# Will this change to a Trainium2 kernel pass its check?

The kernel runs 4 model parts in a row (deberta, fastc, griffin, zamba) on the 8 cores of one Trainium2 chip. It is written with Tile and Bass and kept as a source tree under src/, which a build step joins into one file. The check builds it, runs it in the instruction-level simulator with the race detector on, and compares the outputs with a reference. The source before the change passes.

## The change

~~~diff
--- a/src/common/consts.py
+++ b/src/common/consts.py
@@ -2,7 +2,7 @@
 from src.common.kit import ALU, BF, F32
 EPS = (1e-5, 1e-6)
 def spans(first, last):
-    return [Span("ident", 256, first, last), Span("ident32", 512, first, last), Span("ones", 256, first, last), Span("neghalf", 4, first, last), Span("ones8", 512, first, last)] + [Span(f"eps{e}", 4, first, last) for e in EPS]
+    return [Span("ident", 256, first, last), Span("ident32", 512, first, last), Span("ones", 256, first, last), Span("neghalf", 4, first, last), Span("ones8", 512, first, last), Span("tick", 64, first, last, copies=2)] + [Span(f"eps{e}", 4, first, last) for e in EPS]
 def diagonal(nc, tile, base=0):
     nc.gpsimd.memset(tile, 1.0)
     nc.gpsimd.affine_select(out=tile, in_=tile, pattern=[[-1, tile.shape[-1]]], compare_op=ALU.is_equal, fill=0.0, base=base, channel_multiplier=1)
--- a/src/common/exchange.py
+++ b/src/common/exchange.py
@@ -2,7 +2,7 @@
 from concourse.libnrt import PhysicalAddress, get_dma_mask_from_physical, logical_to_physical_core_id
 CORES = 8
 GROUPS = [list(range(CORES))]
-ROOT_ENGINES = 2
+ROOT_ENGINES = 4
 def route_to_root(arm):
     rank = arm.logical % CORES
     root = logical_to_physical_core_id(arm.logical - rank, arm.node_id_4, trn_type="TRN2")
--- a/src/common/mlp.py
+++ b/src/common/mlp.py
@@ -22,7 +22,7 @@
 def activate(k, b, hT, banks, c):
     n = hT.shape[2]
     ps, act = banks.take([128, CHUNK], F32), k.sb("mlp_act", [128, CHUNK], BF)
-    add_row(k, ps[:n], b.up_row[:, c * CHUNK : (c + 1) * CHUNK], start=True)
+    add_row(k, ps[:n], b.up_row(c), start=True)
     for kt in range(b.n_k):
         k.nc.tensor.matmul(ps[:n], lhsT=hT[:, kt, :], rhs=b.up(kt, c), start=False, stop=kt == b.n_k - 1)
     k.nc.scalar.activation(out=act[:n], in_=ps[:n], func=b.func)
--- a/src/common/rms.py
+++ b/src/common/rms.py
@@ -17,8 +17,8 @@
     n = every.shape[1]
     ps = k.ps(bank, [128, n], F32)
     k.nc.tensor.matmul(ps[:], lhsT=k["ones8"][:], rhs=every[:], start=True, stop=True)
-    root, rb = k.sb(f"{prefix}_rms", [128, n], F32), k.sb(f"{prefix}_rb", [128, n], F32)
-    k.nc.scalar.activation(out=root[:], in_=ps[:], func=AF.Sqrt, bias=k[f"eps{eps}"][:], scale=1.0 / count)
-    k.nc.vector.reciprocal(out=rb[:], in_=root[:])
+    log, rb = k.sb(f"{prefix}_rms", [128, n], F32), k.sb(f"{prefix}_rb", [128, n], F32)
+    k.nc.scalar.activation(out=log[:], in_=ps[:], func=AF.Ln, bias=k[f"eps{eps}"][:], scale=1.0 / count)
+    k.nc.scalar.activation(out=rb[:], in_=log[:], func=AF.Exp, scale=-0.5)
     return rb
 
--- a/src/common/softmax.py
+++ b/src/common/softmax.py
@@ -13,8 +13,8 @@
 class Unit:
     def __init__(self, q, key, bias, pT, qt, on_act, then=None):
         self.q, self.key, self.bias, self.pT, self.qt, self.on_act, self.then = q, key, bias, pT, qt, on_act, then
-def run(k, units, sc, tr):
-    n = len(units)
+def run(k, units, sc, tr, jobs=(), per_step=0):
+    n, jobs = len(units), list(jobs)
     raw, p = {}, {}
     for i in range(-1, n + 2):
         if i + 1 < n:
@@ -27,10 +27,13 @@
             turn(k, tr, p.pop(i - 2)[0], units[i - 2])
             if units[i - 2].then:
                 units[i - 2].then()
+        for job in jobs[:per_step]:
+            job()
+        del jobs[:per_step]
 def scores(k, banks, u):
-    ps = banks.take([128, 1024], F32)
+    ps, q, key = banks.take([128, 1024], F32), u.q(), u.key()
     for lo, hi in ((0, 512), (512, KEYS)):
-        k.nc.tensor.matmul(ps[:, lo:hi], lhsT=u.q, rhs=u.key[:, lo:hi], start=True, stop=True)
+        k.nc.tensor.matmul(ps[:, lo:hi], lhsT=q, rhs=key[:, lo:hi], start=True, stop=True)
     return ps[:, :KEYS]
 def weigh(k, s, bias):
     top, p, total = k.sb("sm_max", [128, 1], F32), k.sb("sm_p", [128, KEYS], BF), k.sb("sm_sum", [128, 1], F32)
@@ -38,9 +41,8 @@
         k.nc.vector.reduce_max(out=top[:], in_=s, axis=mybir.AxisListType.X, negate=True)
     else:
         raw, s = s, k.sb("sm_s", [128, KEYS], F32)[:]
-        k.nc.vector.tensor_tensor_reduce(out=s, in0=raw, in1=bias, scale=1.0, scalar=-HUGE, op0=ALU.add, op1=ALU.max, accum_out=top[:])
-        k.nc.vector.tensor_scalar(out=top[:], in0=top[:], scalar1=-1.0, scalar2=None, op0=ALU.mult)
-    k.nc.scalar.activation(out=p[:], in_=s, func=AF.Exp, bias=top[:], scale=1.0, accum_out=total[:])
+        k.nc.vector.tensor_tensor_reduce(out=s, in0=raw, in1=bias, scale=1.0, scalar=HUGE, op0=ALU.add, op1=ALU.min, accum_out=top[:])
+    k.nc.scalar.activation(out=p[:], in_=s, func=AF.Exp, bias=top[:], scale=1.0 if bias is None else -1.0, accum_out=total[:])
     return p, total
 def scale(k, p, total):
     k.nc.vector.reciprocal(out=total[:], in_=total[:])
--- a/src/common/stream.py
+++ b/src/common/stream.py
@@ -3,6 +3,9 @@
 SEMAPHORES = 14
 PIECE_BYTES = 2048
 DMA_DONE = 16
+class Gate:
+    def __init__(self, name):
+        self.name = name
 class Load:
     def __init__(self, name, shape, pieces):
         self.name, self.shape, self.nbytes = name, shape, 2
@@ -20,7 +23,7 @@
     def __init__(self, kit, loads, base=0):
         self.kit, self.base, self.loads, self.tiles = kit, base, loads, {}
         self.sems = [kit.tc.alloc_semaphore(f"ring{i}") for i in range(SEMAPHORES)]
-        self.held, self.head, self.begun = [], 0, 0
+        self.held, self.head, self.begun, self.turn = [], 0, 0, 0
     def room(self, nbytes):
         off = self.head if self.head + nbytes <= RING_BYTES else 0
         clear = all(off + nbytes <= o or o + n <= off for _, o, n in self.held)
@@ -28,10 +31,13 @@
     def issue(self, count=1):
         k = self.kit
         for load in self.loads[self.begun : self.begun + count]:
+            if isinstance(load, Gate):
+                return
             off = self.room(load.nbytes)
             if off is None:
                 return
-            sem = self.sems[self.begun % SEMAPHORES]
+            sem = self.sems[self.turn % SEMAPHORES]
+            self.turn += 1
             tile = k.arena.at("w_" + load.name, self.base + off, load.shape, BF)
             with k.tc.tile_critical(name="load_" + load.name, done={(sem, DMA_DONE * len(load.pieces)): [tile]}):
                 for where, src in load.pieces:
@@ -40,6 +46,14 @@
             self.held.append((load.name, off, load.nbytes))
             self.head = off + -(-load.nbytes // 32) * 32
             self.begun += 1
+    def after(self, name, arrived):
+        if isinstance(self.loads[self.begun], Gate) and self.loads[self.begun].name == name:
+            tick = self.kit.sb("tick", [1, 16], arrived.dtype)
+            self.kit.nc.sync.dma_start(out=tick[:, : arrived.shape[-1]], in_=arrived)
+            self.begun += 1
+            self.issue(len(self.loads))
+        else:
+            self.loads = [x for x in self.loads if not (isinstance(x, Gate) and x.name == name)]
     def get(self, name):
         return self.tiles[name]
     def release(self, *names):
--- a/src/common/vectors.py
+++ b/src/common/vectors.py
@@ -1,19 +1,32 @@
 from src.common.arena import Span
+from src.common.kit import F32
 ROWS = 96
 def spans(prefix, sizes, first, last):
     return [Span(f"{prefix}_{name}", 2 * n, first, last) for name, n in sizes.items()]
-def spread(k, prefix, names, queue, rows=ROWS):
-    for name, v in names.items():
-        queue.dma_start(out=k.sb(f"{prefix}_{name}", [rows, v.shape[0]])[:], in_=v.partition_broadcast(rows))
-def lay(k, prefix, names, queue):
-    n = next(iter(names.values())).shape[0]
-    tile = k.sb(f"{prefix}_rows1", [1, len(names), n])
-    for i, (name, v) in enumerate(names.items()):
-        queue.dma_start(out=tile[:, i, :], in_=v.unsqueeze(0))
-        k.t[f"{prefix}_{name}"] = tile[:, i, :]
+def spread(k, name, row, bank):
+    n = row.shape[1]
+    ps, tile = k.ps(bank, [128, -(-n // 512) * 512], F32), k.sb(name, [ROWS, n])
+    add_row(k, ps[:ROWS, :n], row, start=True, stop=True)
+    k.nc.scalar.copy(out=tile[:], in_=ps[:ROWS, :n])
+def lay(k, prefix, groups, queue):
+    n = next(iter(groups[0].values())).shape[0]
+    tile = k.sb(f"{prefix}_rows1", [128, max(len(g) for g in groups), n])
+    for q, names in enumerate(groups):
+        for i, (name, v) in enumerate(names.items()):
+            k.t[f"{prefix}_{name}"] = row = tile[32 * q : 32 * q + 1, i, :]
+            queue.dma_start(out=row, in_=v.unsqueeze(0))
+def lay_long(k, name, v, per, queue):
+    tile = k.sb(name, [128, per])
+    for q in range(v.shape[0] // per):
+        queue.dma_start(out=tile[32 * q : 32 * q + 1, :], in_=v[q * per : (q + 1) * per].unsqueeze(0))
+    def piece(c):
+        q, at = divmod(c * 512, per)
+        return tile[32 * q : 32 * q + 1, at : at + 512]
+    return piece
 def add_row(k, ps, row, start=False, stop=False):
     n, width = ps.shape
+    p = row.start_partition()
     for lo in range(0, width, 512):
         hi = min(width, lo + 512)
-        k.nc.tensor.matmul(ps[:, lo:hi], lhsT=k["ones"][:1, :n], rhs=row[:, lo:hi], start=start, stop=stop)
+        k.nc.tensor.matmul(ps[:, lo:hi], lhsT=k["ones"][p : p + 1, :n], rhs=row[:, lo:hi], start=start, stop=stop)
 
--- a/src/deberta/attention.py
+++ b/src/deberta/attention.py
@@ -1,29 +1,31 @@
 from src.common import softmax
 from src.common.arena import Banks
-from src.common.kit import BF, F32
+from src.common.kit import ALU, BF, F32
+from src.deberta import qkv
 from src.deberta.config import HPC, OWN, Q, TOKENS
 PER_HEAD = Q // softmax.QT
 def run(k):
-    mx, out = Banks(k, [6, 7]), k.sb("d_mix", [128, 2, 2, Q])
+    mx, out = Banks(k, [7]), k.sb("d_mix", [128, 2, 2, Q])
+    jobs = qkv.rest(k, 6)
     k.nc.vector.memset(out[64:128, 1], 0.0)
     k.open(k.sb("d_mixr", [128, 2, 8, OWN])[:])
     sums = {}
     def mix(h, pT):
         at = 64 * (h % 2)
         ps = sums[h // 2] = sums.get(h // 2) or mx.take([128, Q], F32)
-        softmax.mix(k, ps[at : at + 64], lambda kt: k["d_va"][:, kt, h, :], pT)
+        softmax.mix(k, ps[at : at + 64], lambda kt: k["d_va"][:, kt, h * 64 : h * 64 + 64], pT)
         if h > 0:
             n = 128 if h == 1 else 64
-            k.nc.vector.tensor_copy(out=out[:n, h // 2, 0, ::-1], in_=ps[:n])
-            k.nc.scalar.copy(out=out[:n, h // 2, 1, ::-1], in_=ps[:n])
-    units = []
-    for h in range(HPC):
-        at, pT = 64 * (h % 2), k.sb("sm_pT", [128, softmax.KT, Q], BF)
-        q, key = k[f"d_q{h // 2}"][at : at + 64], k[f"d_k{h // 2}"][at : at + 64]
-        for qt in range(PER_HEAD):
-            then = (lambda h=h, pT=pT: mix(h, pT)) if qt == PER_HEAD - 1 else None
-            tile = slice(qt * softmax.QT, (qt + 1) * softmax.QT)
-            units.append(softmax.Unit(q[:, tile], key, k["d_bias"][:, h, qt * softmax.QT : qt * softmax.QT + TOKENS], pT, qt, (h + qt) % 2 == 1, then))
-    softmax.run(k, units, Banks(k, [0, 2], 2), Banks(k, [4, 5]))
+            bias = k["d_cols_"].at(f"bv{h // 2}")[:n]
+            k.nc.vector.tensor_scalar(out=out[:n, h // 2, 0, ::-1], in0=ps[:n], scalar1=bias, scalar2=None, op0=ALU.add)
+            k.nc.scalar.add(out=out[:n, h // 2, 1, ::-1], in_=ps[:n], add=bias)
+    def unit(h, qt, pT):
+        at, tile = slice(64 * (h % 2), 64 * (h % 2) + 64), slice(qt * softmax.QT, (qt + 1) * softmax.QT)
+        bias = k["d_bias"][:, h, qt * softmax.QT : qt * softmax.QT + TOKENS]
+        then = (lambda: mix(h, pT)) if qt == PER_HEAD - 1 else None
+        return softmax.Unit(lambda: k[f"d_q{h // 2}"][at, tile], lambda: k[f"d_k{h // 2}"][at], bias, pT, qt, (h + qt) % 2 == 1, then)
+    turned = [k.sb("sm_pT", [128, softmax.KT, Q], BF) for _ in range(2)]
+    units = [unit(h, qt, turned[h % 2]) for h in range(HPC) for qt in range(PER_HEAD)]
+    softmax.run(k, units, Banks(k, [0, 2], 2), Banks(k, [4, 5]), jobs, 2)
     k.window.post(0, out[:].rearrange("p h u q -> p h (u q)"), rearrange="R p h (S t) -> S p h R t")
 
--- a/src/deberta/inputs.py
+++ b/src/deberta/inputs.py
@@ -2,7 +2,7 @@
 from src.common import vectors
 from src.common.arena import Banks
 from src.common.bundle import Bundle
-from src.common.kit import BF, ds
+from src.common.kit import ALU, BF, ds
 from src.deberta.config import D, FF, HPC, KD, OWN, POS, Q, TOKENS
 from src.deberta.plan import BAND, GAINS, ROWS, columns
 def bias_band(k, queue, band):
@@ -18,21 +18,18 @@
     rows = x.rearrange("(a p) f -> p a f", p=128)
     for a in range(0, KD, 2):
         nc.sync.dma_start(out=xs[:, a : a + 2, :], in_=rows[:, a : a + 2, :])
-    k.rank("sync")
     first, second, third = (Bundle(k, f"d_small{i}") for i in range(3))
     k.t["d_cols_"] = cols = columns(ins)
     cols.load(k, first)
-    vectors.spread(k, "d", {"bv": ins["deberta_b_v"]}, first, 128)
     first.start()
+    k.stream.issue(1)
     k.stream.issue(1)
     bias_band(k, second, k.sb("d_bias", [128, HPC, BAND]))
     second.start()
-    k.stream.issue(1)
     own = k.sb("d_xown", [OWN, D])
     third.dma_start(out=own[:], in_=x[ds(k.rank("sync") * OWN, OWN), :])
-    vectors.lay(k, "d", {n: ins["deberta_" + v] for n, v in ROWS.items()}, third)
-    vectors.spread(k, "d", {n: ins["deberta_" + v] for n, v in GAINS.items()}, third)
-    third.dma_start(out=k.sb("d_bup", [1, FF])[:], in_=ins["deberta_b_up"].unsqueeze(0))
+    vectors.lay(k, "d", [{n: ins["deberta_" + v] for n, v in group.items()} for group in (ROWS, GAINS)], third)
+    k.t["d_bups"] = vectors.lay_long(k, "d_bup", ins["deberta_b_up"], FF // 3, third)
     third.start()
     k.stream.issue(6)
 def turn_x(k):
@@ -49,4 +46,7 @@
             nc.vector.tensor_copy(out=xT[:, f, :], in_=ps[:])
         nc.vector.tensor_copy(out=xq[:, f, ::-1], in_=xT[:, f, ds(k.rank("vector") % 2 * Q, Q)])
     k["d_cols_"].build(k, 0)
+    band = k["d_bias"]
+    for h in range(HPC):
+        nc.vector.tensor_scalar(out=band[:, h, :], in0=band[:, h, :], scalar1=-1.0, scalar2=None, op0=ALU.mult)
 
--- a/src/deberta/mlp.py
+++ b/src/deberta/mlp.py
@@ -9,7 +9,7 @@
     ps = k.ps(0, [128, 1024], F32)
     def up(kt, c):
         return k.stream.get(f"d_up{c // 2}")[:, kt, c % 2 * CHUNK : (c % 2 + 1) * CHUNK]
-    block = Block(up, lambda m: k.stream.get(f"d_down{m // 8}")[:, m % 8, :], KD, KF, D, AF.Gelu_apprx_tanh, k["d_bup"], (k["d_ba"], k["d_bdown"]))
+    block = Block(up, lambda m: k.stream.get(f"d_down{m // 8}")[:, m % 8, :], KD, KF, D, AF.Gelu_apprx_tanh, k["d_bups"], (k["d_ba"], k["d_bdown"]))
     feed_forward(k, block, ps[:OWN], hT, hid, Banks(k, [2, 3, 6]), Banks(k, [4, 5]), between)
     k.stream.release(*(f"d_up{i}" for i in range(3)), *(f"d_down{i}" for i in range(3)))
     y = k.sb("d_y2", [OWN, D], F32)
--- a/src/deberta/output.py
+++ b/src/deberta/output.py
@@ -1,10 +1,13 @@
-from src.common import norms
+from src.common import norms, vectors
 from src.common.arena import Banks
 from src.common.kit import ALU, F32, ds
 from src.common.vectors import add_row
+from src.deberta.plan import GAINS
 from src.deberta.config import D, EPS, KD, OWN
 def run(k):
     nc, w = k.nc, k.stream.get("d_wo")
+    for name in GAINS:
+        vectors.spread(k, "d_" + name, k["d_" + name], 2)
     own = k.sb("d_mixo", [128, 2, 4, OWN])
     halves = k["d_mixr"][:].rearrange("p h (g u) t -> p h g (u t)", u=2)
     for h in range(2):
--- a/src/deberta/plan.py
+++ b/src/deberta/plan.py
@@ -8,20 +8,20 @@
 BAND = TOKENS + Q - 128
 def spans():
     out = [
-        Span("d_x", KD * D * 2, "d.in", "d.qkv"), Span("d_xT", KD * TOKENS * 2, "d.in", "d.qkv"), Span("d_xq", KD * Q * 2, "d.in", "d.qkv"),
+        Span("d_x", KD * D * 2, "d.in", "d.qkv"), Span("d_xT", KD * TOKENS * 2, "d.in", "d.attn"), Span("d_xq", KD * Q * 2, "d.in", "d.attn"),
         Span("d_xown", D * 2, "d.in", "d.out"),
         Span("d_kT", TOKENS * 2, "d.qkv", "d.attn", copies=2), Span("d_qT", Q * 2, "d.qkv", "d.attn", copies=2),
-        Span("d_va", 6 * WID * 2, "d.qkv", "d.attn"), Span("d_bias", HPC * BAND * 2, "d.in", "d.attn"), Span("d_bup", FF * 2, "d.in", "d.mlp"),
+        Span("d_va", 6 * WID * 2, "d.qkv", "d.attn"), Span("d_bias", HPC * BAND * 2, "d.in", "d.attn"), Span("d_bup", FF // 3 * 2, "d.in", "d.mlp"),
         Span("d_mix", 4 * Q * 2, "d.attn", "d.out"), Span("d_mixr", 16 * OWN * 2, "d.attn", "d.out"), Span("d_mixo", 8 * OWN * 2, "d.out", "d.out"),
         Span("d_y", D * 4, "d.out", "d.out"), Span("d_n", D * 2, "d.out", "d.mlp"), Span("d_hT", KD * 96 * 2, "d.out", "d.mlp"),
         Span("d_x1", D * 4, "d.out", "d.end"), Span("d_hid", KF * 96 * 2, "d.mlp", "d.mlp"),
         Span("d_y2", D * 4, "d.end", "d.end"), Span("d_n2", D * 4, "d.end", "d.end", copies=2), Span("y0", D * 2, "d.end", "f.ffn1"),
     ]
-    out += vectors.spans("d", {n: D for n in GAINS} | {"bv": WID, "rows1": len(ROWS) * D}, "d.in", "d.end")
-    out += Columns.spans("d_cols", 4 + 2 * KD, "d.in", "d.qkv", "d.mlp")
+    out += vectors.spans("d", {n: D for n in GAINS} | {"rows1": len(ROWS) * D}, "d.in", "d.end")
+    out += Columns.spans("d_cols", 6 + 2 * KD, "d.in", "d.qkv", "d.mlp")
     return out + softmax.spans("d.attn", "d.attn", Q) + norms.spans("d.out", "d.end")
 def columns(ins):
-    entries = [(f"{n}{i}", row(ins["deberta_b_" + n[1]][lo:hi])) for n in ("bq", "bk") for i, (lo, hi) in enumerate(((0, 128), (128, 192)))]
+    entries = [(f"{n}{i}", row(ins["deberta_b_" + n[1]][lo:hi])) for n in ("bq", "bk", "bv") for i, (lo, hi) in enumerate(((0, 128), (128, 192)))]
     entries += [("ga", rows_of(ins["deberta_g_a"])), ("ba", rows_of(ins["deberta_b_a"]))]
     return Columns("d_cols", entries)
 def loads(ins):
--- a/src/deberta/qkv.py
+++ b/src/deberta/qkv.py
@@ -3,35 +3,30 @@
 from src.common.matmul import accumulate
 from src.deberta.config import HPC, KD, Q, TOKENS, WID
 PARTS = ((0, 128), (128, 64))
-def keys(k, w, cols):
-    banks = Banks(k, [0, 1, 2, 3])
-    for i, (at, n) in enumerate(PARTS):
-        kT = k.sb("d_kT", [128, TOKENS])
-        k.t[f"d_k{i}"] = kT
-        for lo in (0, Q):
-            ps = banks.take([128, Q], F32)
-            accumulate(k.nc, ps[:n], [(w[:, f, WID + at : WID + at + n], k["d_xT"][:, f, lo : lo + Q]) for f in range(KD)])
-            k.nc.scalar.add(out=kT[:n, lo : lo + Q], in_=ps[:n], add=cols.at(f"bk{i}")[:n])
-def queries(k, w, cols):
-    banks = Banks(k, [4, 5])
-    for i, (at, n) in enumerate(PARTS):
-        qT = k.sb("d_qT", [128, Q])
-        k.t[f"d_q{i}"] = qT
-        ps = banks.take([128, Q], F32)
-        accumulate(k.nc, ps[:n], [(w[:, f, at : at + n], k["d_xq"][:, f, :]) for f in range(KD)])
-        k.nc.vector.tensor_scalar(out=qT[:n], in0=ps[:n], scalar1=cols.at(f"bq{i}")[:n], scalar2=0.125, op0=ALU.add, op1=ALU.mult)
-def values(k, w):
-    va = k.sb("d_va", [128, 6, WID])
-    banks = Banks(k, [6, 7])
-    for t in range(6):
-        ps = banks.take([128, WID], F32)
-        accumulate(k.nc, ps[:], [(k["d_xT"][:, f, t * 128 : (t + 1) * 128], w[:, f, 2 * WID : 3 * WID]) for f in range(KD)])
-        k.nc.vector.tensor_tensor(out=va[:, t, :], in0=ps[:], in1=k["d_bv"][:], op=ALU.add)
-    k.t["d_va"] = va[:].rearrange("p t (h e) -> p t h e", h=HPC)
-def run(k):
-    w, cols = k.stream.get("d_qkv"), k["d_cols_"]
-    keys(k, w, cols)
-    queries(k, w, cols)
-    values(k, w)
-    k.stream.release("d_qkv")
+def keys(k, i, lo, ps):
+    (at, n), w = PARTS[i], k.stream.get("d_qkv")
+    kT = k.t.setdefault(f"d_k{i}", None) or k.sb("d_kT", [128, TOKENS])
+    k.t[f"d_k{i}"] = kT
+    accumulate(k.nc, ps[:n], [(w[:, f, WID + at : WID + at + n], k["d_xT"][:, f, lo : lo + Q]) for f in range(KD)])
+    k.nc.scalar.add(out=kT[:n, lo : lo + Q], in_=ps[:n], add=k["d_cols_"].at(f"bk{i}")[:n])
+def queries(k, i, ps):
+    (at, n), w = PARTS[i], k.stream.get("d_qkv")
+    qT = k.t[f"d_q{i}"] = k.sb("d_qT", [128, Q])
+    accumulate(k.nc, ps[:n], [(w[:, f, at : at + n], k["d_xq"][:, f, :]) for f in range(KD)])
+    k.nc.vector.tensor_scalar(out=qT[:n], in0=ps[:n], scalar1=k["d_cols_"].at(f"bq{i}")[:n], scalar2=-0.125, op0=ALU.add, op1=ALU.mult)
+def values(k, t, ps):
+    w = k.stream.get("d_qkv")
+    accumulate(k.nc, ps[:, :WID], [(k["d_xT"][:, f, t * 128 : (t + 1) * 128], w[:, f, 2 * WID : 3 * WID]) for f in range(KD)])
+    k.nc.scalar.copy(out=k["d_va"][:, t, :], in_=ps[:, :WID])
+def first(k):
+    banks = Banks(k, [4, 5, 6])
+    for lo in (0, Q):
+        keys(k, 0, lo, banks.take([128, Q], F32))
+    queries(k, 0, banks.take([128, Q], F32))
+def rest(k, bank):
+    k.sb("d_va", [128, 6, WID])
+    def on_bank(f, *args):
+        return lambda: f(k, *args, k.ps(bank, [128, Q], F32))
+    jobs = [on_bank(values, t) for t in range(6)] + [on_bank(keys, 1, lo) for lo in (0, Q)] + [on_bank(queries, 1)]
+    return jobs + [lambda: k.stream.release("d_qkv")]
 
--- a/src/fastc/attention.py
+++ b/src/fastc/attention.py
@@ -1,6 +1,6 @@
 from src.common import softmax
 from src.common.arena import Banks
-from src.common.kit import BF, F32
+from src.common.kit import ALU, BF, F32
 from src.fastc.config import EDGE, OWN, WIN
 HALF = 384
 def run(k):
@@ -10,14 +10,14 @@
     def mix(half, pT):
         ps = mx.take([128, HALF], F32)
         softmax.mix(k, ps[:64], lambda kt: k["f_va"][:, kt, :], pT)
-        nc.vector.tensor_copy(out=out[:, 4 * half : 4 * half + 4, :OWN], in_=ps[:64].rearrange("p (s t) -> p s t", s=4))
+        nc.vector.tensor_scalar(out=out[:, 4 * half : 4 * half + 4, :OWN], in0=ps[:64].rearrange("p (s t) -> p s t", s=4), scalar1=k["f_cols_"].at("bv"), scalar2=None, op0=ALU.add)
     units = []
     for half in range(2):
         pT = k.sb("sm_pT", [128, softmax.KT, HALF], BF)
         for qt in range(3):
             at = half * HALF + qt * softmax.QT
             then = (lambda half=half, pT=pT: mix(half, pT)) if qt == 2 else None
-            units.append(softmax.Unit(k["f_qT"][:, at : at + softmax.QT], k["f_kT"][:], None, pT, qt, qt == 1, then))
+            units.append(softmax.Unit(lambda at=at: k["f_qT"][:, at : at + softmax.QT], lambda: k["f_kT"][:], None, pT, qt, qt == 1, then))
     softmax.run(k, units, Banks(k, [0, 2], 2), Banks(k, [4, 5]))
     left, right = slice(OWN, OWN + EDGE), slice(OWN + EDGE, WIN)
     for dst, src in (((slice(1, 8), left), (slice(0, 7), slice(OWN - EDGE, OWN))), ((0, left), (7, slice(OWN - EDGE, OWN))),
--- a/src/fastc/ffn.py
+++ b/src/fastc/ffn.py
@@ -12,7 +12,7 @@
     ps = k.ps(0, [128, D], F32)
     def up(kt, c):
         return k.stream.get(f"f_up{i}{c // 2}")[:, kt, c % 2 * CHUNK : (c % 2 + 1) * CHUNK]
-    body = Block(up, lambda m: k.stream.get(f"f_dn{i}{m // 8}")[:, m % 8, :], KD, KF, D, AF.Silu, k[f"f_bup{i}"], (row,))
+    body = Block(up, lambda m: k.stream.get(f"f_dn{i}{m // 8}")[:, m % 8, :], KD, KF, D, AF.Silu, k[f"f_bups{i}"], (row,))
     feed_forward(k, body, ps[:OWN], hT, hid, Banks(k, [1, 2, 3]), Banks(k, [6, 7]), between)
     k.stream.release(*(f"f_{m}{i}{c}" for m in ("up", "dn") for c in range(2)))
     nc.vector.scalar_tensor_tensor(out=out, in0=ps[:OWN], scalar=0.5, in1=x, op0=ALU.mult, op1=ALU.add)
--- a/src/fastc/inputs.py
+++ b/src/fastc/inputs.py
@@ -9,10 +9,8 @@
     small = Bundle(k, "f_small", k.nc.gpsimd)
     cols.load(k, small)
     for i in (1, 2):
-        small.dma_start(out=k.sb(f"f_bup{i}", [1, FF])[:], in_=ins[f"fastc_b_f{i}up"].unsqueeze(0))
-    vectors.lay(k, "f", {n: ins["fastc_" + v] for n, v in ROWS.items()}, small)
-    vectors.spread(k, "f", {n: ins["fastc_" + v] for n, v in GAINS.items()}, small)
-    vectors.spread(k, "f", {"bv": ins["fastc_b_v"]}, small, 128)
+        k.t[f"f_bups{i}"] = vectors.lay_long(k, f"f_bup{i}", ins[f"fastc_b_f{i}up"], FF // 4, small)
+    vectors.lay(k, "f", [{n: ins["fastc_" + v] for n, v in group.items()} for group in (ROWS, GAINS)], small)
     for name in ("cos", "sin"):
         k.t["f_" + name] = raw = k.sb("f_raw", [128, 6, 32])
         small.dma_start(out=raw[:], in_=ins["fastc_" + name].rearrange("(a p) e -> p a e", p=128))
@@ -37,6 +35,8 @@
         nc.gpsimd.affine_select(out=cols, in_=cols, pattern=[[1, rows]], compare_op=ALU.not_equal, fill=1.0, base=row0, channel_multiplier=-1)
 def build(k):
     nc, cols = k.nc, k["f_cols_"]
+    for name in GAINS:
+        vectors.spread(k, "f_" + name, k["f_" + name], 7)
     cols.build(k, 1)
     for i, name in enumerate(("cos", "sin")):
         ps, four = k.ps(2 + i, [128, 768], BF), k.sb("f_cs", [128, 6, 128])
--- a/src/fastc/plan.py
+++ b/src/fastc/plan.py
@@ -9,7 +9,7 @@
     s = Span
     out = [
         s("f_n", D * 2, "f.ffn1", "f.end", copies=2), s("f_hT", KD * WIN * 2, "f.ffn1", "f.end", copies=2),
-        s("f_bup1", FF * 2, "d.in", "f.ffn1"), s("f_bup2", FF * 2, "d.in", "f.ffn2"), s("f_hid1", KF * OWN * 2, "f.ffn1"), s("f_hid2", KF * OWN * 2, "f.ffn2"),
+        s("f_bup1", FF // 4 * 2, "d.in", "f.ffn1"), s("f_bup2", FF // 4 * 2, "d.in", "f.ffn2"), s("f_hid1", KF * OWN * 2, "f.ffn1"), s("f_hid2", KF * OWN * 2, "f.ffn2"),
         s("f_x1", D * 4, "f.ffn1", "f.out"),
         s("f_hall", KD * TOKENS * 2, "f.ffn1", "f.qkv"), s("f_edge", D * 4, "f.ffn1", "f.out"),
         s("f_raw", 6 * 64, "d.in", "d.mlp", copies=2), s("f_cs", 6 * 128 * 2, "d.mlp", copies=2), s("f_C", TOKENS * 2, "d.mlp", "f.qkv"), s("f_S", TOKENS * 2, "d.mlp", "f.qkv"),
@@ -19,10 +19,10 @@
         s("f_va", 6 * HD * 2, "f.qkv", "f.attn"), s("f_mix", 8 * WIN * 2, "f.attn", "f.out"), s("f_mixr", 8 * WIN * 2, "f.attn", "f.out"),
         s("f_x2", D * 4, "f.out", "f.ffn2"), s("f_sig", KD * WIN * 4, "f.conv"), s("f_uT", KD * WIN * 2, "f.conv"),
         s("f_sT", KD * OWN * 2, "f.conv"), s("f_cv", D * 4, "f.conv"), s("f_x3", D * 4, "f.conv", "f.end"),
-        s("f_x4", D * 4, "f.end"), s("f_n5", D * 4, "f.end", copies=2), s("y1", D * 2, "f.end", "g.in"), s("f_bv", HD * 2, "d.in", "f.qkv"),
+        s("f_x4", D * 4, "f.end"), s("f_n5", D * 4, "f.end", copies=2), s("y1", D * 2, "f.end", "g.in"),
     ]
     out += vectors.spans("f", {n: D for n in GAINS} | {"rows1": len(ROWS) * D}, "d.in", "f.end")
-    out += Columns.spans("f_cols", 86, "d.in", "d.mlp", "f.end")
+    out += Columns.spans("f_cols", 87, "d.in", "d.mlp", "f.end")
     return out + softmax.spans("f.attn", "f.attn", 384) + norms.spans("f.ffn1", "f.end")
 def columns(ins):
     def v(name):
@@ -31,7 +31,7 @@
         return x[32:64], x[0:32]
     entries = [(n, rows_of(v(n))) for n in ("g_f1", "b_f1", "g_a", "b_a", "g_c", "b_c", "b_pw1", "g_dw", "b_dw", "g_f2", "b_f2")]
     entries.append(("taps", [(0, v("taps").rearrange("j (f w) -> (j f) w", w=128))]))
-    entries += [("bqk", row(v("b_q"), v("b_k"))), ("bsw", row(*swap(v("b_q")), *swap(v("b_k"))))]
+    entries += [("bv", row(v("b_v"))), ("bqk", row(v("b_q"), v("b_k"))), ("bsw", row(*swap(v("b_q")), *swap(v("b_k"))))]
     return Columns("f_cols", entries)
 def loads(ins):
     every = slice(None)
--- a/src/fastc/qkv.py
+++ b/src/fastc/qkv.py
@@ -42,7 +42,7 @@
     for t in range(6):
         ps = banks.take([128, HD], F32)
         accumulate(nc, ps[:], [(hall[:, f, t * 128 : (t + 1) * 128], w[:, f, 256:320]) for f in range(KD)])
-        nc.vector.tensor_tensor(out=va[:, t, :], in0=ps[:], in1=k["f_bv"][:], op=ALU.add)
+        nc.scalar.copy(out=va[:, t, :], in_=ps[:])
     k.stream.release("f_qkv")
 def run(k):
     gather(k)
--- a/src/schedule.py
+++ b/src/schedule.py
@@ -42,7 +42,7 @@
     z_inputs.patterns(k)
 def deberta(k):
     d_inputs.turn_x(k)
-    d_qkv.run(k)
+    d_qkv.first(k)
     d_attention.run(k)
     d_output.run(k)
     d_mlp.run(k, lambda: f_inputs.build(k))
@@ -100,6 +100,7 @@
     got = g_mlp.expect(k)
     g_mlp.down(k, hid)
     k.stream.release("g_down")
+    z_inproj.norm_factor(k)
     k.idle(99)
     z_inproj.project(k)
     z_inproj.residual(k)
@@ -110,9 +111,9 @@
     g_mlp.finish(k, 1, got)
     z_output.project(k)
     k.window.deliver(g_mlp.rows(k)[:])
+    export.store(k, 2, y2)
     k.open(root=y3)
     k.window.deliver(z_output.finish(k)[:]).close()
-    export.store(k, 2, y2)
     export.store(k, 3, y3)
 def run(tc, ins, outs):
     k = Kit(tc, ins, outs)
--- a/src/zamba/inproj.py
+++ b/src/zamba/inproj.py
@@ -10,12 +10,13 @@
     own = k["y2T"][:, :TOKENS]
     k.window.post(0, own, repeat="R p t -> S p R t")
     k.window.post(1, rms.own_squares(k, "z", 7, [own])[:], repeat="R p t -> S (R p) t")
+def norm_factor(k):
+    return rms.spread(k, "z", 6, k["z_ss8"], BLOCK, EPS)
 def residual(k):
     k.nc.vector.tensor_copy(out=k.sb("z_x", [128, 2, TOKENS])[:], in_=k["z_h"][:, ds((k.rank("vector") % 4) * 2, 2), :])
 def project(k):
-    nc, wf, h = k.nc, k["z_wf"], k["z_h"]
+    nc, wf, h, rb = k.nc, k["z_wf"], k["z_h"], k["z_rb"]
     banks = Banks(k, [0, 1, 2, 3])
-    rb = rms.spread(k, "z", 6, k["z_ss8"], BLOCK, EPS)
     gz, u = k.sb("z_gz", [128, HEADS, TOKENS]), k.sb("z_u", [128, TILES, TOKENS + PAD + 1])
     nc.gpsimd.memset(u[:, :, :PAD], 0.0)
     def product(at, n):
--- a/src/zamba/inputs.py
+++ b/src/zamba/inputs.py
@@ -13,7 +13,7 @@
     small.start()
 def patterns(k):
     nc = k.nc
-    mask = k.sb("z_mask", [128, 384], F32)
+    mask = k.sb("z_mask", [128, 384])
     nc.gpsimd.memset(mask[:], 0.0)
     for lo, n in ((0, 256), (256, 128)):
         nc.gpsimd.affine_select(out=mask[:, lo : lo + n], in_=mask[:, lo : lo + n], pattern=[[1, n]], compare_op=ALU.is_ge, fill=FAR, base=0, channel_multiplier=-1)
--- a/src/zamba/plan.py
+++ b/src/zamba/plan.py
@@ -10,12 +10,12 @@
     s = Span
     out = [
         s("z_h", KB * ROW, "g.mlp", "z.proj"), s("z_ss8", 2 * ROW, "g.mlp", "z.proj"), s("z_x", 2 * ROW, "z.proj", "z.end"), s("z_wf", KB * COLS * 2, "g.in", "z.proj"), s("fold_t", 2 * 320 * 2, "f.ffn2", "z.proj", copies=2),
-        s("z_diag", TAPS * TILES * 256, "f.ffn1", "z.conv"), s("z_mask", 384 * 4, "d.in", "z.ssd"), s("z_sel", HEADS * 512, "d.in", "z.ssd"), s("z_one", 4 * TOKENS, "d.in", "z.ssd"),
+        s("z_diag", TAPS * TILES * 256, "f.ffn1", "z.conv"), s("z_mask", 384 * 2, "d.in", "z.ssd"), s("z_sel", HEADS * 512, "d.in", "z.ssd"), s("z_one", 4 * TOKENS, "d.in", "z.ssd"),
         s("z_negA", 4, "f.ffn1", "z.ssd"), s("z_skip", 4 * HEADS, "f.ffn1", "z.ssd"), s("z_skip16", 2 * HEADS, "d.in", "f.ffn1"),
         s("z_gz", HEADS * ROW, "z.proj", "z.ssd"), s("z_t", 2 * ROW, "z.proj", copies=3), s("z_u", TILES * (TOKENS + PAD + 1) * 2, "z.proj", "z.conv"),
         s("z_uc", TILES * ROW, "z.conv", "z.ssd"), s("z_dt", 2 * ROW, "z.proj", "z.ssd", copies=3), s("z_run", 64, "z.ssd"),
-        s("z_G", 384 * 4, "z.ssd"), s("z_diff", 384 * 4, "z.ssd", copies=2), s("z_fade", 384 * 4, "z.ssd", copies=2), s("z_link", 384 * 2, "z.ssd", copies=2),
-        s("z_vd", 2 * HEADS * 256, "z.ssd"), s("z_mg", 2 * ROW, "z.ssd", copies=5), s("z_mo", HEADS * ROW, "z.ssd", "z.out"),
+        s("z_G", 384 * 2, "z.ssd"), s("z_fade", 384 * 2, "z.ssd", copies=4), s("z_link", 384 * 2, "z.ssd", copies=2),
+        s("z_vd", 2 * HEADS * 256, "z.ssd"), s("z_mg", 2 * ROW, "z.ssd", copies=8), s("z_mo", HEADS * ROW, "z.ssd", "z.out"),
         s("z_part", FT * ROW, "z.out"), s("z_got", 16 * ROW, "z.conv", "z.end"), s("zo_ss8", 2 * ROW, "z.conv", "z.end"), s("z_yt", 4 * ROW, "z.end"), s("y3T", 2 * ROW, "z.end"), s("z_rows", 2 * ROW, "z.end"),
     ]
     out += Columns.spans("z_cols", 16 + TAPS * TILES + HEADS + 2, "d.in", "f.ffn1", "z.end")
--- a/src/zamba/ssd.py
+++ b/src/zamba/ssd.py
@@ -8,7 +8,8 @@
     for b in range(2):
         for i, t in enumerate((run, dt)):
             k.nc.tensor.transpose(ps[:, b, i * HEADS : (i + 1) * HEADS], t[:, b * 128 : (b + 1) * 128], k["ident32"][:HEADS, :HEADS])
-    k.nc.vector.tensor_copy(out=cols[:], in_=ps[:])
+    k.nc.vector.tensor_scalar(out=cols[:, :, :HEADS], in0=ps[:, :, :HEADS], scalar1=-1.0, scalar2=None, op0=ALU.mult)
+    k.nc.vector.tensor_copy(out=cols[:, :, HEADS:], in_=ps[:, :, HEADS:])
     return cols
 def scaled_values(k, cols):
     banks, vd = Banks(k, [4, 5]), k.sb("z_vd", [128, 2, HEADS, HD])
@@ -19,32 +20,39 @@
         for h in range(HEADS):
             k.nc.vector.tensor_scalar(out=vd[:, b, h, :], in0=ps[:, h, :], scalar1=cols[:, b, HEADS + h : HEADS + h + 1], scalar2=None, op0=ALU.mult)
     return vd
+def fades(k, cols):
+    nc, banks, out = k.nc, Banks(k, [0, 1]), []
+    run = k["z_dts"][1]
+    for h in range(HEADS):
+        ps, fade = banks.take([128, 384], F32), k.sb("z_fade", [128, 384])
+        for b, lo, n in BLOCKS:
+            nc.tensor.matmul(ps[:, lo : lo + n], lhsT=k["z_sel"][:, h, :], rhs=run[:, TOKENS - n :], start=b == 0, stop=False, skip_group_check=True)
+        nc.tensor.matmul(ps[:], lhsT=k["ident"][:], rhs=k["z_mask"][:], start=False, stop=True, skip_group_check=True)
+        for b, lo, n in BLOCKS:
+            nc.scalar.activation(out=fade[:, lo : lo + n], in_=ps[:, lo : lo + n], func=AF.Exp, bias=cols[:, b, h : h + 1], scale=1.0)
+        out.append(fade)
+    return out
 def run(k):
     nc, uc = k.nc, k["z_uc"]
     cols = token_columns(k)
-    vd = scaled_values(k, cols)
     put, get = uc[:, HEADS, :], uc[:, HEADS + 1, :]
-    ps, G = k.ps(7, [128, 384], F32), k.sb("z_G", [128, 384], F32)
+    ps, G = k.ps(7, [128, 384], F32), k.sb("z_G", [128, 384])
     for b, lo, n in BLOCKS:
         nc.tensor.matmul(ps[:, lo : lo + n], lhsT=put[:, b * 128 : (b + 1) * 128], rhs=get[:, TOKENS - n :], start=True, stop=True)
     nc.vector.tensor_copy(out=G[:], in_=ps[:])
-    spread, mixes = Banks(k, [0, 1]), Banks(k, [2, 3])
+    fade = fades(k, cols)
+    vd = scaled_values(k, cols)
+    mixes = Banks(k, [2, 3])
     k.t["z_mgs"], mo = [], k.sb("z_mo", [128, HEADS, TOKENS])
     for h in range(HEADS):
-        ps = spread.take([128, TOKENS], F32)
-        nc.tensor.matmul(ps[:], lhsT=k["z_sel"][:, h, :], rhs=k["z_dts"][1][:], start=True, stop=True)
-        diff, fade, link = k.sb("z_diff", [128, 384], F32), k.sb("z_fade", [128, 384], F32), k.sb("z_link", [128, 384])
-        for b, lo, n in BLOCKS:
-            part = slice(lo, lo + n)
-            nc.vector.scalar_tensor_tensor(out=diff[:, part], in0=ps[:, TOKENS - n :], scalar=cols[:, b, h : h + 1], in1=k["z_mask"][:, part], op0=ALU.subtract, op1=ALU.add)
-        nc.scalar.activation(out=fade[:], in_=diff[:], func=AF.Exp)
-        nc.vector.tensor_tensor(out=link[:], in0=fade[:], in1=G[:], op=ALU.mult)
+        link = k.sb("z_link", [128, 384])
+        nc.vector.tensor_tensor(out=link[:], in0=fade[h][:], in1=G[:], op=ALU.mult)
         ps = mixes.take([128, TOKENS], F32)
         for b, lo, n in BLOCKS:
             nc.tensor.matmul(ps[:, TOKENS - n :], lhsT=vd[:, b, h, :], rhs=link[:, lo : lo + n], start=b == 0, stop=b == 1)
         t, mg = k.sb("z_mg", [128, TOKENS], F32), k.sb("z_mg", [128, TOKENS], F32)
         nc.vector.scalar_tensor_tensor(out=t[:], in0=uc[:, h, :], scalar=k["z_skip"][:, h : h + 1], in1=ps[:], op0=ALU.mult, op1=ALU.add)
         nc.vector.tensor_tensor(out=mg[:], in0=t[:], in1=k["z_gz"][:, h, :], op=ALU.mult)
-        nc.vector.tensor_scalar(out=mo[:, h, :], in0=mg[:], scalar1=k["z_cols_"].at("g_o", h), scalar2=None, op0=ALU.mult)
+        nc.scalar.activation(out=mo[:, h, :], in_=mg[:], func=AF.Copy, scale=k["z_cols_"].at("g_o", h))
         k["z_mgs"].append(mg)
 
~~~

## Review

The diff touches the weight stream, softmax, row layout, DeBERTa order, Zamba decay and the output export, and its spans come from src/common/arena.py. How does the arena place spans and rotate copies, and what does it do with lifetimes and banks?

~~~text
$ cat -n src/common/arena.py | sed -n '1,55p'
1	from concourse import bass
2	SBUF_BYTES = 192 * 1024
3	BANK_BYTES = 2048
4	BANKS = 8
5	ALIGN = 32
6	class Span:
7	    def __init__(self, name, nbytes, first, last=None, copies=1):
8	        self.name, self.first, self.last, self.copies = name, first, last or first, copies
9	        self.nbytes = -(-nbytes // ALIGN) * ALIGN
10	def lay_out(spans, stages, base):
11	    at = {s: i for i, s in enumerate(stages)}
12	    named = {}
13	    for s in spans:
14	        one = named.setdefault(s.name, (s.nbytes, s.copies, []))
15	        assert one[:2] == (s.nbytes, s.copies) and at[s.first] <= at[s.last], s.name
16	        one[2].append((at[s.first], at[s.last]))
17	    placed, plan = [], {}
18	    def weight(item):
19	        _, (nbytes, copies, lives) = item
20	        return -sum(b - a for a, b in lives), -nbytes * copies
21	    for name, (nbytes, copies, lives) in sorted(named.items(), key=weight):
22	        size = nbytes * copies
23	        busy = sorted((o, o + n) for o, n, other in placed if any(x <= b and a <= y for a, b in lives for x, y in other))
24	        off = base
25	        for lo, hi in busy:
26	            if off + size <= lo:
27	                break
28	            off = max(off, hi)
29	        assert off + size <= SBUF_BYTES, f"{name}: {off + size} bytes of {SBUF_BYTES}"
30	        placed.append((off, size, lives))
31	        plan[name] = (off, nbytes, copies)
32	    return plan
33	class Arena:
34	    def __init__(self, tc, stack, spans, stages, base):
35	        self.plan = lay_out(spans, stages, base)
36	        self.turn = {}
37	        self.sbuf = stack.enter_context(tc.tile_pool(name="arena", bufs=1))
38	        self.psum = stack.enter_context(tc.tile_pool(name="banks", bufs=1, space=bass.MemoryType.PSUM))
39	    def sb(self, name, shape, dtype):
40	        off, nbytes, copies = self.plan[name]
41	        i = self.turn.get(name, 0)
42	        self.turn[name] = i + 1
43	        return self.sbuf.tile(shape, dtype, name=f"{name}_{i}", tag=f"{name}_{i}", offset=off + nbytes * (i % copies))
44	    def at(self, name, off, shape, dtype):
45	        return self.sbuf.tile(shape, dtype, name=name, tag=name, offset=off)
46	    def ps(self, bank, shape, dtype):
47	        i = self.turn["bank"] = self.turn.get("bank", 0) + 1
48	        return self.psum.tile(shape, dtype, name=f"ps{i}", tag=f"ps{i}", offset=bank * BANK_BYTES)
49	class Banks:
50	    def __init__(self, kit, banks, width=1):
51	        self.kit, self.banks, self.width, self.i = kit, banks, width, 0
52	    def take(self, shape, dtype):
53	        bank = self.banks[self.i % len(self.banks)]
54	        self.i += 1
55	        return self.kit.ps(bank, shape, dtype)
~~~

src/common/arena.py lines 10 to 32 place spans by whole stage lifetimes and line 43 rotates copies. The diff adds Gate and after() to the stream and moves the y2 store in src/schedule.py. Where are the window, the gates and the stores there?

~~~text
$ cat -n src/schedule.py | sed -n '80,129p'
80	        ts.append(g_channels.expect(k, "g_tall"))
81	        g_recurrent.scan(k, half, g_recurrent.gates(k, u[half]), *parts[half])
82	        k.idle(5)
83	    k.stream.release("g_ri")
84	    ahead = []
85	    for half in range(2):
86	        ahead.append(g_output.expect(k))
87	        g_output.project(k, half, ts[half])
88	        k.idle(4)
89	    k.stream.release("g_wo")
90	    got = g_mlp.expect(k)
91	    g_mlp.down(k, g_mlp.hidden(k, *ahead[0]))
92	    return got, ahead[1]
93	def zamba(k, got, ahead):
94	    y2, y3 = export.columns(k, 2, 4, 128), export.columns(k, 3, 2, 256)
95	    z_inproj.expect(k)
96	    hid = g_mlp.hidden(k, *ahead)
97	    k.stream.release("g_gu")
98	    g_mlp.finish(k, 0, got)
99	    z_inproj.gather(k)
100	    got = g_mlp.expect(k)
101	    g_mlp.down(k, hid)
102	    k.stream.release("g_down")
103	    k.idle(99)
104	    z_inproj.project(k)
105	    z_inproj.residual(k)
106	    z_inproj.convolution(k)
107	    z_output.expect(k, y2)
108	    z_ssd.run(k)
109	    z_output.squares(k)
110	    g_mlp.finish(k, 1, got)
111	    z_output.project(k)
112	    k.window.deliver(g_mlp.rows(k)[:])
113	    k.open(root=y3)
114	    k.window.deliver(z_output.finish(k)[:]).close()
115	    export.store(k, 2, y2)
116	    export.store(k, 3, y3)
117	def run(tc, ins, outs):
118	    k = Kit(tc, ins, outs)
119	    k.add, k.ds = ALU.add, ds
120	    with ExitStack() as stack:
121	        spans = consts.spans(STAGES[0], STAGES[-1]) + warm.spans(STAGES[0], STAGES[-1]) + mlp.spans("d.mlp", "f.ffn2") + d_plan.spans() + f_plan.spans() + g_plan.spans() + z_plan.spans()
122	        k.arena = Arena(tc, stack, spans, STAGES, RING_BYTES)
123	        k.stream = Stream(k, d_plan.loads(k.ins) + f_plan.loads(k.ins) + g_plan.loads(k.ins) + z_plan.loads(k))
124	        stack.enter_context(tc.manual_schedule())
125	        consts.build(k)
126	        warm.build(k)
127	        load_inputs(k)
128	        deberta(k)
129	        zamba(k, *griffin(k, fastc(k)))
~~~

The diff changes ROOT_ENGINES in src/common/exchange.py from 2 to 4. Who uses that number, and does a semaphore count depend on it?

~~~text
$ cat -n src/common/exchange.py | sed -n '1,37p'
1	from concourse import mybir
2	from concourse.libnrt import PhysicalAddress, get_dma_mask_from_physical, logical_to_physical_core_id
3	CORES = 8
4	GROUPS = [list(range(CORES))]
5	ROOT_ENGINES = 2
6	def route_to_root(arm):
7	    rank = arm.logical % CORES
8	    root = logical_to_physical_core_id(arm.logical - rank, arm.node_id_4, trn_type="TRN2")
9	    free = get_dma_mask_from_physical(arm.pa.phys, root)
10	    usable = [e for e in range(16) if free >> e & 1]
11	    first = rank * ROOT_ENGINES
12	    mask = sum(1 << usable[(first + i) % len(usable)] for i in range(ROOT_ENGINES))
13	    return rank, PhysicalAddress.from_phys(root), mask
14	class Part:
15	    def __init__(self, buf, place, src=None):
16	        self.buf, self.place, self.src = buf, place, src
17	class Window:
18	    def __init__(self, kit, dsts, root=None):
19	        self.kit, self.dsts, self.root = kit, dsts, root
20	        outs = dsts + ([root.buf] if root else [])
21	        self.block = kit.tc.collective(replica_groups=GROUPS, shared_outs=outs, sems=len(outs))
22	        self.cc = self.block.__enter__()
23	    def post(self, i, src, **pattern):
24	        cc, dst = self.cc, self.dsts[i]
25	        inc = cc.remote_dma_broadcast_einops(dst, src, remote_sem=cc.sems[i], **pattern)
26	        cc.wait_inc(cc.sems[i], inc, acquire=[dst])
27	        return self
28	    def deliver(self, src):
29	        cc, root, sem = self.cc, self.root, self.cc.sems[len(self.dsts)]
30	        for arm in self.kit.tc.SwitchCoreId([mybir.EngineType.Pool]):
31	            rank, pa, mask = route_to_root(arm)
32	            cc.remote_dma(root.place(rank), src, remote_sem=sem, pid=pa.pnc, routing_id=pa.rid, dma_engine_mask=mask)
33	            if rank == 0:
34	                cc.wait_inc(sem, CORES * ROOT_ENGINES, acquire=[root.buf])
35	        return self
36	    def close(self):
37	        self.block.__exit__(None, None, None)
~~~

src/schedule.py line 123 joins loads that hold no Gate in the diff, and src/common/exchange.py line 34 waits for CORES times ROOT_ENGINES, so a count hazard is open. How do export.columns, rows and store move the delivered roots?

~~~text
$ cat -n src/common/export.py | sed -n '1,11p'
1	from src.common.exchange import CORES, Part
2	from src.common.kit import BF
3	def rows(k, index, n, f):
4	    buf = k.nc.dram_tensor(f"root_out{index}", [CORES * n, f], BF)[:, :]
5	    return Part(buf, lambda r: buf[r * n : (r + 1) * n, :])
6	def columns(k, index, a, f):
7	    buf = k.nc.dram_tensor(f"root_out{index}", [a * 128, CORES * f], BF)[:, :]
8	    parts = buf.rearrange("(a p) f -> p a f", p=128)
9	    return Part(buf, lambda r: parts[:, :, r * f : (r + 1) * f])
10	def store(k, index, part):
11	    k.nc.sync.dma_start(out=k.outs[index][:, :], in_=part.buf, cond=k.rank("sync") < 1)
~~~

In the diff the softmax negates the bias and the scores and takes a minimum. What were the steps before, and which scalar constants, tiles and orders do they use?

~~~text
$ cat -n src/common/softmax.py | sed -n '1,59p'
1	from concourse import mybir
2	from src.common.arena import Span
3	from src.common.kit import AF, ALU, BF, F32
4	KEYS, KT, QT = 768, 6, 128
5	HUGE = 3.0e38
6	def spans(first, last, queries):
7	    return [
8	        Span("sm_s", KEYS * 4, first, last, copies=3),
9	        Span("sm_p", KEYS * 2, first, last, copies=3),
10	        Span("sm_max", 4, first, last, copies=4), Span("sm_sum", 4, first, last, copies=4),
11	        Span("sm_pT", KT * queries * 2, first, last, copies=2),
12	    ]
13	class Unit:
14	    def __init__(self, q, key, bias, pT, qt, on_act, then=None):
15	        self.q, self.key, self.bias, self.pT, self.qt, self.on_act, self.then = q, key, bias, pT, qt, on_act, then
16	def run(k, units, sc, tr):
17	    n = len(units)
18	    raw, p = {}, {}
19	    for i in range(-1, n + 2):
20	        if i + 1 < n:
21	            raw[i + 1] = scores(k, sc, units[i + 1])
22	        if 0 <= i < n:
23	            p[i] = weigh(k, raw.pop(i), units[i].bias)
24	        if 0 <= i - 1 < n:
25	            scale(k, *p[i - 1])
26	        if 0 <= i - 2 < n:
27	            turn(k, tr, p.pop(i - 2)[0], units[i - 2])
28	            if units[i - 2].then:
29	                units[i - 2].then()
30	def scores(k, banks, u):
31	    ps = banks.take([128, 1024], F32)
32	    for lo, hi in ((0, 512), (512, KEYS)):
33	        k.nc.tensor.matmul(ps[:, lo:hi], lhsT=u.q, rhs=u.key[:, lo:hi], start=True, stop=True)
34	    return ps[:, :KEYS]
35	def weigh(k, s, bias):
36	    top, p, total = k.sb("sm_max", [128, 1], F32), k.sb("sm_p", [128, KEYS], BF), k.sb("sm_sum", [128, 1], F32)
37	    if bias is None:
38	        k.nc.vector.reduce_max(out=top[:], in_=s, axis=mybir.AxisListType.X, negate=True)
39	    else:
40	        raw, s = s, k.sb("sm_s", [128, KEYS], F32)[:]
41	        k.nc.vector.tensor_tensor_reduce(out=s, in0=raw, in1=bias, scale=1.0, scalar=-HUGE, op0=ALU.add, op1=ALU.max, accum_out=top[:])
42	        k.nc.vector.tensor_scalar(out=top[:], in0=top[:], scalar1=-1.0, scalar2=None, op0=ALU.mult)
43	    k.nc.scalar.activation(out=p[:], in_=s, func=AF.Exp, bias=top[:], scale=1.0, accum_out=total[:])
44	    return p, total
45	def scale(k, p, total):
46	    k.nc.vector.reciprocal(out=total[:], in_=total[:])
47	    k.nc.gpsimd.tensor_scalar(out=p[:], in0=p[:], scalar1=total[:], scalar2=1.0, op0=ALU.mult, op1=ALU.mult)
48	def turn(k, banks, p, u):
49	    ps = banks.take([128, KT, QT], BF)
50	    for kt in range(KT):
51	        k.nc.tensor.transpose(ps[:, kt, :], p[:, kt * 128 : (kt + 1) * 128], k["ident"][:])
52	    dst = u.pT[:, :, u.qt * QT : (u.qt + 1) * QT]
53	    if u.on_act:
54	        k.nc.scalar.copy(out=dst, in_=ps[:])
55	    else:
56	        k.nc.vector.tensor_copy(out=dst, in_=ps[:])
57	def mix(k, ps, values, pT):
58	    for kt in range(KT):
59	        k.nc.tensor.matmul(ps, lhsT=values(kt), rhs=pT[:, kt, :], start=kt == 0, stop=kt == KT - 1)
~~~

The diff feeds zamba/ssd.py with a bfloat16 mask and PSUM accumulation. What did src/zamba/ssd.py do before, and which tiles does it read?

~~~text
$ cat -n src/zamba/ssd.py | sed -n '1,49p'
1	from src.common.arena import Banks
2	from src.common.kit import AF, ALU, BF, F32
3	from src.zamba.config import HEADS, HD, TOKENS
4	BLOCKS = ((0, 0, 256), (1, 256, 128))
5	def token_columns(k):
6	    dt, run = k["z_dts"]
7	    ps, cols = k.ps(6, [128, 2, 2 * HEADS], F32), k.sb("z_run", [128, 2, 2 * HEADS], F32)
8	    for b in range(2):
9	        for i, t in enumerate((run, dt)):
10	            k.nc.tensor.transpose(ps[:, b, i * HEADS : (i + 1) * HEADS], t[:, b * 128 : (b + 1) * 128], k["ident32"][:HEADS, :HEADS])
11	    k.nc.vector.tensor_copy(out=cols[:], in_=ps[:])
12	    return cols
13	def scaled_values(k, cols):
14	    banks, vd = Banks(k, [4, 5]), k.sb("z_vd", [128, 2, HEADS, HD])
15	    for b in range(2):
16	        ps = banks.take([128, HEADS, HD], BF)
17	        for h in range(HEADS):
18	            k.nc.tensor.transpose(ps[:, h, :], k["z_uc"][:, h, b * 128 : (b + 1) * 128], k["ident"][:])
19	        for h in range(HEADS):
20	            k.nc.vector.tensor_scalar(out=vd[:, b, h, :], in0=ps[:, h, :], scalar1=cols[:, b, HEADS + h : HEADS + h + 1], scalar2=None, op0=ALU.mult)
21	    return vd
22	def run(k):
23	    nc, uc = k.nc, k["z_uc"]
24	    cols = token_columns(k)
25	    vd = scaled_values(k, cols)
26	    put, get = uc[:, HEADS, :], uc[:, HEADS + 1, :]
27	    ps, G = k.ps(7, [128, 384], F32), k.sb("z_G", [128, 384], F32)
28	    for b, lo, n in BLOCKS:
29	        nc.tensor.matmul(ps[:, lo : lo + n], lhsT=put[:, b * 128 : (b + 1) * 128], rhs=get[:, TOKENS - n :], start=True, stop=True)
30	    nc.vector.tensor_copy(out=G[:], in_=ps[:])
31	    spread, mixes = Banks(k, [0, 1]), Banks(k, [2, 3])
32	    k.t["z_mgs"], mo = [], k.sb("z_mo", [128, HEADS, TOKENS])
33	    for h in range(HEADS):
34	        ps = spread.take([128, TOKENS], F32)
35	        nc.tensor.matmul(ps[:], lhsT=k["z_sel"][:, h, :], rhs=k["z_dts"][1][:], start=True, stop=True)
36	        diff, fade, link = k.sb("z_diff", [128, 384], F32), k.sb("z_fade", [128, 384], F32), k.sb("z_link", [128, 384])
37	        for b, lo, n in BLOCKS:
38	            part = slice(lo, lo + n)
39	            nc.vector.scalar_tensor_tensor(out=diff[:, part], in0=ps[:, TOKENS - n :], scalar=cols[:, b, h : h + 1], in1=k["z_mask"][:, part], op0=ALU.subtract, op1=ALU.add)
40	        nc.scalar.activation(out=fade[:], in_=diff[:], func=AF.Exp)
41	        nc.vector.tensor_tensor(out=link[:], in0=fade[:], in1=G[:], op=ALU.mult)
42	        ps = mixes.take([128, TOKENS], F32)
43	        for b, lo, n in BLOCKS:
44	            nc.tensor.matmul(ps[:, TOKENS - n :], lhsT=vd[:, b, h, :], rhs=link[:, lo : lo + n], start=b == 0, stop=b == 1)
45	        t, mg = k.sb("z_mg", [128, TOKENS], F32), k.sb("z_mg", [128, TOKENS], F32)
46	        nc.vector.scalar_tensor_tensor(out=t[:], in0=uc[:, h, :], scalar=k["z_skip"][:, h : h + 1], in1=ps[:], op0=ALU.mult, op1=ALU.add)
47	        nc.vector.tensor_tensor(out=mg[:], in0=t[:], in1=k["z_gz"][:, h, :], op=ALU.mult)
48	        nc.vector.tensor_scalar(out=mo[:, h, :], in0=mg[:], scalar1=k["z_cols_"].at("g_o", h), scalar2=None, op0=ALU.mult)
49	        k["z_mgs"].append(mg)
~~~

src/zamba/ssd.py lines 28 to 30 started both blocks; the decay path in the diff starts the first alone, so columns 256 to 383 may be added to stale PSUM. Which pages under docs/ describe what start does to a bank and to columns that it does not write?

~~~text
$ grep -rnE 'start=(True|False)|start flag|accumulation group|zero region' docs
(library or docs, not printed)
~~~

docs/trainium-docs/memories/02-psum.md lines 105 to 170 say start clears the written bits of the whole bank on the 32-partition quadrants that the matmul writes, and a matmul without start overwrites where the bit is clear. Both decay blocks write the same partitions, so the unstarted block overwrites. That closes the stale PSUM hazard. Next, add_row in the diff slices ones at row partitions 32, 64 and 96. Which shape does src/common/consts.py give the ones tile, and the identity tile that the mask matmul reads?

~~~text
$ cat -n src/common/consts.py | sed -n '1,17p'
1	from src.common.arena import Span
2	from src.common.kit import ALU, BF, F32
3	EPS = (1e-5, 1e-6)
4	def spans(first, last):
5	    return [Span("ident", 256, first, last), Span("ident32", 512, first, last), Span("ones", 256, first, last), Span("neghalf", 4, first, last), Span("ones8", 512, first, last)] + [Span(f"eps{e}", 4, first, last) for e in EPS]
6	def diagonal(nc, tile, base=0):
7	    nc.gpsimd.memset(tile, 1.0)
8	    nc.gpsimd.affine_select(out=tile, in_=tile, pattern=[[-1, tile.shape[-1]]], compare_op=ALU.is_equal, fill=0.0, base=base, channel_multiplier=1)
9	def build(k):
10	    nc = k.nc
11	    diagonal(nc, k.sb("ident", [128, 128], BF)[:])
12	    diagonal(nc, k.sb("ident32", [128, 128], F32)[:])
13	    nc.gpsimd.memset(k.sb("ones", [128, 128], BF)[:], 1.0)
14	    nc.gpsimd.memset(k.sb("neghalf", [128, 1], F32)[:], -0.5)
15	    nc.gpsimd.memset(k.sb("ones8", [8, 128], F32)[:], 1.0)
16	    for e in EPS:
17	        nc.gpsimd.memset(k.sb(f"eps{e}", [128, 1], F32)[:], e)
~~~

The store of y2 now stands inside an open window, so the window's acquire must be matched against lib. In which lib/ files do collective, shared_outs and wait_inc live?

~~~text
$ grep -rnE 'shared_outs|def collective|def wait_inc|acquired' lib/concourse
(library or docs, not printed)
~~~

The grep pointed to lib/concourse/tile.py lines 652 to 751 for the acquire. What does wait_inc do for later readers, and may a reader outside the scope follow it while the scope is open?

~~~text
$ cat -n lib/concourse/tile.py | sed -n '694,773p'
(library or docs, not printed)
~~~

lib/concourse/tile.py lines 737 to 764 show that readers follow the announced arrivals. The engine count of a delivery is unresolved: src/common/exchange.py line 34 waits for 32 after the change. Which lines of lib/concourse/tile.py tie dma_engine_mask, its bit count and a remote increment together?

~~~text
$ grep -rnE 'bit_count|dma_engine_mask|num_engines|per.engine|16 // ' lib/concourse/tile.py
(library or docs, not printed)
~~~

src/common/exchange.py line 12 picks ROOT_ENGINES engines for the mask and line 34 scales the wait with the same constant, so one increment per engine is likely. The rows at partitions 32, 64 and 96 feed matmuls of one contraction row. Where do docs/ limit the start partition of operands, and is 96 allowed?

~~~text
$ grep -rnE '(partition|row).*(0, ?32, ?64|0/32/64|32.*64.*96)' docs/trainium-docs/engines/01-tensor-engine.md
(library or docs, not printed)
~~~

docs/trainium-docs/engines/01-tensor-engine.md line 431 allows starts at 0, 32, 64 and 96, so row layout on partition 96 is legal. Three points stay open: src/common/exchange.py has no printed line proving four usable engines per pair, the seed of the softmax min was not read, and arena placement at d.attn was not worked out in full. Does the changed kernel pass the check, with these three points weighed as likely safe?

## Verdict

1. The change delays DeBERTa projections, moves biases past softmax, packs rows, moves decay into PSUM, uses four delivery engines and stores y2 earlier.
2. Jobs: two per step from step -1 finish the values at step 1 and the second keys and queries at step 3. The first mix comes at step 4, the scores of head 2 at step 5. d_xT and d_xq now live to d.attn.
3. Ring: no Gate is in the loads, so turn equals begun and semaphores rotate as before.
4. Decay: the second block has start=False, but 02-psum.md lines 111 to 129 say that start clears the bits of the whole bank on the quadrants written, here the same for both blocks, so it overwrites; the mask then adds. Four z_fade and eight z_mg copies are asked for.
5. Rows: ones has 128 partitions (consts.py line 13), and starts 0, 32, 64, 96 are allowed (01-tensor-engine.md line 431).
6. Bias: query and band are negated, min gives minus the maximum, scale -1 restores the sign. The seed of the min was not read: open.
7. Delivery: the mask (exchange.py line 12) and the wait (line 34) scale with the same ROOT_ENGINES, so the wait for 32 likely matches one increment per engine. Four usable engines per pair: open, likely. The y2 store follows the acquire (tile.py lines 739 to 760).
8. The heaviest risk is arena room at d.attn, where placement was not computed: open, likely fits. Likely outcome: passes.

Forecast: passes.

## The check

~~~text
tile_stack_deberta_fastc_griffin_zamba.py: 50 modules, 1706 lines
Relative error of output 0 in the simulator: 3.490e-03
Relative error of output 1 in the simulator: 4.743e-03
Relative error of output 2 in the simulator: 7.249e-03
Relative error of output 3 in the simulator: 8.370e-03
1 passed
~~~

## What the pass rests on

The changed kernel passes with output 3 at 8.370e-03, so min and four engines worked in this run. Its decay path rests on one start per head's tile, by the rule read in docs/trainium-docs/memories/02-psum.md. Does the simulator reject the sum when the first matmul of fades in src/zamba/ssd.py no longer starts bank 0 or 1?

In fades of src/zamba/ssd.py the first matmul has start=True, which clears the written bits of its whole bank on the partitions it writes, the same as those of the later matmuls. The second block and the mask then rely on that clearing. Before this, project in src/zamba/inproj.py lines 17 to 24 fills banks 0 to 3 with products of other PSUM tensors. With no start, their bits in columns 0 to 255 stay set, and the decay matmul would add onto another tensor's product. The PSUM check should refuse that as a bad read, with no race, deadlock or build error.

~~~diff
--- a/src/zamba/ssd.py
+++ b/src/zamba/ssd.py
@@ -26,7 +26,7 @@
     for h in range(HEADS):
         ps, fade = banks.take([128, 384], F32), k.sb("z_fade", [128, 384])
         for b, lo, n in BLOCKS:
-            nc.tensor.matmul(ps[:, lo : lo + n], lhsT=k["z_sel"][:, h, :], rhs=run[:, TOKENS - n :], start=b == 0, stop=False, skip_group_check=True)
+            nc.tensor.matmul(ps[:, lo : lo + n], lhsT=k["z_sel"][:, h, :], rhs=run[:, TOKENS - n :], start=False, stop=False, skip_group_check=True)
         nc.tensor.matmul(ps[:], lhsT=k["ident"][:], rhs=k["z_mask"][:], start=False, stop=True, skip_group_check=True)
         for b, lo, n in BLOCKS:
             nc.scalar.activation(out=fade[:, lo : lo + n], in_=ps[:, lo : lo + n], func=AF.Exp, bias=cols[:, b, h : h + 1], scale=1.0)
~~~

The build should succeed and the simulator run should stop in Zamba's fades with a "potentially conflicting with" error on a matmul in src/zamba/ssd.py, a bad read of PSUM bytes that another tensor wrote.

~~~text
tile_stack_deberta_fastc_griffin_zamba.py: 50 modules, 1706 lines
E   concourse.bass_interp.WorkerFailure: Worker process crashed during simulation: 1 (exit code 1), 3 (exit code 1), 4 (exit code 1), 5 (exit code 1), 6 (exit code 1), 7 (exit code 1)
E   Worker 1 raised RuntimeError: Attempt to read data for psum tensor ps193_4052 (id: 193) accessed memory that's potentially conflicting with
E     - ps182_3961 (debug: Some(OpDebugInfo(OpDebugInfoData { op_name: None, tensorizer_id: None, filename: Some("tile_stack_deberta_fastc_griffin_zamba.py"), lineno: Some(103), bass_funcname: Some("common_arena__Arena.ps"), kernel_name: Some("test_tile_stack_deberta_fastc_griffin_zamba:timed_kernel"), 
E    [len(self.mem_ids) = 224]
E   caused by RuntimeError: in instruction I-4054: OpDebugInfo(OpDebugInfoData { op_name: None, tensorizer_id: None, filename: Some("tile_stack_deberta_fastc_griffin_zamba.py"), lineno: Some(1537), bass_funcname: Some("zamba_ssd__fades"), kernel_name: Some("test_tile_stack_deberta_fastc_griffin_zamba:timed_kernel"), 
E   (The other workers' errors are in this exception's `raised`, and on stderr.)
1 failed
~~~

## Why

In fades of src/zamba/ssd.py, each head's PSUM tile on bank 0 or 1 receives two decay blocks and then the mask. In the version that passed, the first block's matmul has start=True and the others start=False. With that first start also False, the run stopped inside fades: ps193_4052 accessed memory potentially conflicting with ps182_3961. This bears out that the decay sum relies on that start. The runs do not isolate the mask, the moved DeBERTa jobs, the arena placement, the four delivery engines or the earlier y2 store, which only the one passing run backs together. In these runs, the sums in src/zamba/ssd.py whose first matmul carried start=True held, the mixes before the change as well as fades after it, and the sum in fades that lost its start failed.

Read before the verdict: src/common/arena.py:1-55, src/schedule.py:80-129, src/common/exchange.py:1-37, src/common/export.py:1-11, src/common/softmax.py:1-59, src/zamba/ssd.py:1-49, src/common/consts.py:1-17, lib/concourse/tile.py:694-773.
